# Will this change to a Trainium2 kernel pass its check?

The kernel runs 3 model parts in a row (internlm, longf, tinymoe) on the 8 cores of one Trainium2 chip. It is written with Tile and Bass and kept as a source tree under src/, which a build step joins into one file. The check builds it, runs it in the instruction-level simulator with the race detector on, and compares the outputs with a reference. The source before the change passes.

## The change

~~~diff
--- a/src/common/softmax.py
+++ b/src/common/softmax.py
@@ -1,8 +1,13 @@
 from src.common.matmul import accumulate
 from src.common.types import ACT, ALU, X
 SECOND = 10
+POOLED = (0, 3)
 def ring(k, name, u, n):
     return getattr(k.t, name if u < SECOND else name + "2")[:, u % 2, 0:n]
+def counted(u):
+    return sum((v in POOLED) == (u in POOLED) for v in range(u + 1))
+def weighed(k, engine, u):
+    engine.wait_ge(k.s.nw if u in POOLED else k.s.nm, counted(u))
 def scores_pe(k, u, s, parts, masks, free):
     pe = k.nc.tensor
     for sem, value in free:
@@ -17,22 +22,25 @@
 def exp_act(k, u, s, n):
     act = k.nc.scalar
     if u >= 2:
-        act.wait_ge(k.s.nm, u - 1)
+        weighed(k, act, u - 2)
     act.wait_ge(k.s.mx, u + 1)
     act.activation(ring(k, "p", u, n), s[:, 0:n], ACT.Exp, bias=k.t.stat[:, u, 0:1], accum_out=k.t.stat[:, u, 1:2]).then_inc(k.s.ex, 1)
-def weigh_dve(k, u, n):
-    dve = k.nc.vector
-    dve.wait_ge(k.s.ex, u + 1)
-    dve.reciprocal(k.t.stat[:, u, 2:3], k.t.stat[:, u, 1:2]).then_inc(k.s.rc, 1)
+def reciprocal_dve(k, u):
+    k.nc.vector.wait_ge(k.s.ex, u + 1)
+    k.nc.vector.reciprocal(k.t.stat[:, u, 2:3], k.t.stat[:, u, 1:2]).then_inc(k.s.rc, 1)
+def weigh(k, u, n):
+    engine, nm = (k.nc.gpsimd, k.s.nw) if u in POOLED else (k.nc.vector, k.s.nm)
+    if u not in POOLED:
+        reciprocal_dve(k, u)
     if u >= 2:
-        dve.wait_ge(k.s.pt, u - 1)
-    dve.wait_ge(k.s.rc, u + 1)
-    dve.tensor_scalar(ring(k, "pn", u, n), ring(k, "p", u, n), k.t.stat[:, u, 2:3], None, ALU.mult).then_inc(k.s.nm, 1)
+        engine.wait_ge(k.s.pt, u - 1)
+    engine.wait_ge(k.s.rc, u + 1)
+    engine.tensor_scalar(ring(k, "pn", u, n), ring(k, "p", u, n), k.t.stat[:, u, 2:3], None, ALU.mult).then_inc(nm, 1)
 def turn_pe(k, u, n, bank, free):
     pe = k.nc.tensor
     for sem, value in free:
         pe.wait_ge(sem, value)
-    pe.wait_ge(k.s.nm, u + 1)
+    weighed(k, pe, u)
     for lo in range(0, n, 128):
         last = pe.transpose(bank[:, lo : lo + 128], ring(k, "pn", u, n)[:, lo : lo + 128], k.t.ident)
     last.then_inc(k.s.pt, 1)
--- a/src/internlm/attend.py
+++ b/src/internlm/attend.py
@@ -28,10 +28,10 @@
 def exp_act(k, u):
     both(k.nc.scalar, u, k.s.mx)
     softmax.exp_act(k, u, where(k, u)[3], where(k, u)[2])
-def weigh_dve(k, u):
-    softmax.weigh_dve(k, u, where(k, u)[2])
+def weigh(k, u):
+    softmax.weigh(k, u, where(k, u)[2])
 def turn_pe(k, u):
-    free = [(k.s.ex, 9)] if u == 9 else [(k.s.te, u), (k.s.ke, 2 if u < GROUP else 3)]
+    free = [(k.s.ex, 9)] if u == 9 else [(k.s.te, u), (k.s.ke, min(u // GROUP + 2, 4))]
     softmax.turn_pe(k, u, where(k, u)[2], where(k, u)[4], free)
 def turned_act(k, u):
     softmax.turned(k, u, where(k, u)[2], where(k, u)[4], k.nc.scalar)
--- a/src/internlm/heads.py
+++ b/src/internlm/heads.py
@@ -1,12 +1,13 @@
 from src.common.types import ACT
 from src.internlm.config import SCALE, TILES
+LAST = TILES - 1
 def turned(k, i):
-    return k.bank16[4 if i < 3 else 1][:, 0:384].rearrange("e (h t) -> e h t", h=3)
+    return k.bank16[4 if i < LAST else 1][:, 0:384].rearrange("e (h t) -> e h t", h=3)
 def pe(k, i):
     pe, t = k.nc.tensor, k.t
-    if i == 2:
-        pe.wait_ge(k.s.te, 2)
-    if i == 3:
+    if 2 <= i < LAST:
+        pe.wait_ge(k.s.te, 2 * (i - 1))
+    if i == LAST:
         pe.wait_ge(k.s.xe, 2 * TILES)
     if i >= 1:
         pe.wait_ge(k.s.ke, i)
--- a/src/internlm/plan.py
+++ b/src/internlm/plan.py
@@ -14,7 +14,7 @@
     "x": (A, (128, 5, 2048), BF), "wq": (A + 20480, (128, 16, 256), BF), "wk": (A + 28672, (128, 16, 128), BF), "wv": (A + 32768, (128, 16, 128), BF),
     "wo": (W, (128, 16, 512), BF), "mixT": (W + 16384, (128, 2, 8, 2, 128), BF), "mixT0": (W + 24576, (128, 8, 2, 64), BF),
 }
-LOCAL = "idl con sq tx xe acc rp ra ve kt ke sc mx ex rc nm pt te pv me ob yb0 oo ys nt nv".split()
+LOCAL = "idl con sq tx xe acc rp ra ve kt ke sc mx ex rc nm nw pt te pv me ob yb0 oo ys nt nv".split()
 REMOTE = ["x1r0", "x1t0", "x1t1", "y0r"]
 SENT = ["x1s", "x1s0", "y0s"]
 def rows_of_x(k, i):
--- a/src/longf/attend.py
+++ b/src/longf/attend.py
@@ -21,8 +21,8 @@
     softmax.max_dve(k, u, scores_bank(k, u), where(u)[2])
 def exp_act(k, u):
     softmax.exp_act(k, u, scores_bank(k, u), where(u)[2])
-def weigh_dve(k, u):
-    softmax.weigh_dve(k, u, where(u)[2])
+def weigh(k, u):
+    softmax.weigh(k, u, where(u)[2])
 def turn_pe(k, u):
     softmax.turn_pe(k, u, where(u)[2], k.bank16[4 - 2 * (u % 2)], [(k.s.te, u - 1)])
 def turned_act(k, u):
--- a/src/order/attention.py
+++ b/src/order/attention.py
@@ -1,4 +1,4 @@
-from src.common import consts, warm
+from src.common import consts, softmax, warm
 from src.common.routes import IDS, rank
 from src.internlm import attend, gather, heads, norm, output, plan, project, turn
 from src.internlm.config import MATES
@@ -46,69 +46,70 @@
     attend.scores_pe(k, 0)
     attend.scores_pe(k, 1)
     project.pe(k, 2, 12, 16)
-    project.pe(k, 3, 0, 6)
+    project.pe(k, 3, 0, 4)
     attend.turn_pe(k, 0)
-    project.pe(k, 3, 6, 8)
+    project.pe(k, 3, 4, 6)
     attend.turn_pe(k, 1)
     attend.mix_pe(k, 0)
-    project.pe(k, 3, 8, 9)
+    project.pe(k, 3, 6, 9)
     heads.pe(k, 2)
     attend.mix_pe(k, 1)
     project.pe(k, 3, 9, 12)
     attend.scores_pe(k, 2)
     attend.scores_pe(k, 3)
     project.pe(k, 3, 12, 16)
+    attend.turn_pe(k, 2)
     turn.pe(k, 4)
-    attend.turn_pe(k, 2)
-    project.pe(k, 4, 0, 2)
     attend.turn_pe(k, 3)
     attend.mix_pe(k, 2)
     heads.pe(k, 3)
-    project.pe(k, 4, 2, 6)
     attend.mix_pe(k, 3)
     attend.scores_pe(k, 4)
     attend.scores_pe(k, 5)
-    project.pe(k, 4, 6, 11)
+    project.pe(k, 4, 0, 5)
+    attend.turn_pe(k, 4)
+    project.pe(k, 4, 5, 7)
+    attend.turn_pe(k, 5)
+    attend.mix_pe(k, 4)
+    project.pe(k, 4, 7, 8)
+    attend.mix_pe(k, 5)
     attend.scores_pe(k, 6)
     attend.scores_pe(k, 7)
-    attend.turn_pe(k, 4)
-    project.pe(k, 4, 11, 14)
-    attend.turn_pe(k, 5)
-    attend.mix_pe(k, 4)
-    project.pe(k, 4, 14, 16)
-    attend.mix_pe(k, 5)
+    project.pe(k, 4, 8, 16)
     by_half(k, k.nc.tensor, first_pe, second_pe)
 def first_pe(k):
     s = k.s
-    for b in range(2):
-        output.next_pe(k, 0, b, (s.ex, 6))
-    for u in (6, 7):
-        attend.turn_pe(k, u)
-        attend.mix_pe(k, u)
+    output.next_pe(k, 0, 0, (s.ex, 6))
+    attend.turn_pe(k, 6)
+    output.next_pe(k, 0, 1, (s.ex, 6))
+    attend.turn_pe(k, 7)
     heads.pe(k, 4)
+    attend.mix_pe(k, 6)
+    attend.mix_pe(k, 7)
     attend.scores_pe(k, 8)
     attend.scores_pe(k, 9)
     for b in range(2):
         output.next_pe(k, 1, b, (s.yb0, b + 1))
     attend.turn_pe(k, 8)
+    attend.turn_pe(k, 9)
     attend.mix_pe(k, 8)
-    attend.turn_pe(k, 9)
+    attend.mix_pe(k, 9)
     lproject.pe(k, 0, 0, (s.yb0, 4))
-    attend.mix_pe(k, 9)
     lproject.pe(k, 1, 1, (s.ex, 10))
 def second_pe(k):
     s = k.s
-    for u in (6, 7):
-        attend.turn_pe(k, u)
-        attend.mix_pe(k, u)
+    attend.turn_pe(k, 6)
+    attend.turn_pe(k, 7)
+    attend.mix_pe(k, 6)
+    attend.mix_pe(k, 7)
     heads.pe(k, 4)
     attend.scores_pe(k, 8)
     attend.scores_pe(k, 9)
     output.next_pe(k, 0, 0, (s.ex, 6))
     attend.turn_pe(k, 8)
+    attend.turn_pe(k, 9)
+    output.next_pe(k, 0, 1, (s.ex, 6))
     attend.mix_pe(k, 8)
-    output.next_pe(k, 0, 1, (s.ex, 6))
-    attend.turn_pe(k, 9)
     attend.mix_pe(k, 9)
     lproject.pe(k, 0, 1, (s.yb0, 2))
     output.next_pe(k, 1, 0, (s.ld, 1))
@@ -128,26 +129,26 @@
     attend.exp_act(k, 0)
     attend.exp_act(k, 1)
     norm.last_act(k)
+    attend.turned_act(k, 0)
     project.value_act(k, 2)
-    attend.turned_act(k, 0)
     attend.turned_act(k, 1)
     heads.act(k, 2)
     attend.exp_act(k, 2)
     attend.exp_act(k, 3)
+    attend.turned_act(k, 2)
     project.value_act(k, 3)
-    attend.turned_act(k, 2)
     attend.turned_act(k, 3)
     heads.act(k, 3)
     attend.exp_act(k, 4)
     attend.exp_act(k, 5)
     attend.turned_act(k, 4)
+    attend.turned_act(k, 5)
     attend.exp_act(k, 6)
     attend.exp_act(k, 7)
-    attend.turned_act(k, 5)
+    project.value_act(k, 4)
     attend.turned_act(k, 6)
     attend.turned_act(k, 7)
     heads.act(k, 4)
-    project.value_act(k, 4)
     attend.exp_act(k, 8)
     attend.exp_act(k, 9)
     attend.turned_act(k, 8)
@@ -171,31 +172,31 @@
     turn.dve(k, 3, 1)
     attend.max_dve(k, 0)
     attend.max_dve(k, 1)
+    softmax.reciprocal_dve(k, 0)
     project.products_dve(k, 2)
-    attend.weigh_dve(k, 0)
-    attend.weigh_dve(k, 1)
+    attend.weigh(k, 1)
     attend.mixed_dve(k, 0)
     attend.mixed_dve(k, 1)
     attend.max_dve(k, 2)
     attend.max_dve(k, 3)
+    attend.weigh(k, 2)
+    softmax.reciprocal_dve(k, 3)
     project.products_dve(k, 3)
     project.sums(k, 3, 1, k.nc.vector)
-    attend.weigh_dve(k, 2)
     turn.dve(k, 4, 0)
-    attend.weigh_dve(k, 3)
-    turn.dve(k, 4, 1)
     attend.mixed_dve(k, 2)
     attend.mixed_dve(k, 3)
     attend.max_dve(k, 4)
     attend.max_dve(k, 5)
-    attend.weigh_dve(k, 4)
+    attend.weigh(k, 4)
+    attend.weigh(k, 5)
+    turn.dve(k, 4, 1)
+    attend.mixed_dve(k, 4)
+    attend.mixed_dve(k, 5)
     attend.max_dve(k, 6)
     attend.max_dve(k, 7)
-    attend.weigh_dve(k, 5)
-    attend.mixed_dve(k, 4)
-    attend.weigh_dve(k, 6)
-    attend.weigh_dve(k, 7)
-    attend.mixed_dve(k, 5)
+    attend.weigh(k, 6)
+    attend.weigh(k, 7)
     project.products_dve(k, 4)
     project.sums(k, 4, 1, k.nc.vector)
     by_half(k, k.nc.vector, first_dve, second_dve)
@@ -207,9 +208,9 @@
     attend.max_dve(k, 8)
     attend.max_dve(k, 9)
     output.next_dve(k, 1, 0)
-    attend.weigh_dve(k, 8)
+    attend.weigh(k, 8)
     output.next_dve(k, 1, 1)
-    attend.weigh_dve(k, 9)
+    attend.weigh(k, 9)
     attend.mixed_dve(k, 8)
     lproject.dve(k, 0, 0)
     attend.mixed_dve(k, 9)
@@ -220,9 +221,9 @@
     attend.mixed_dve(k, 7)
     attend.max_dve(k, 8)
     attend.max_dve(k, 9)
-    attend.weigh_dve(k, 8)
+    attend.weigh(k, 8)
     output.next_dve(k, 0, 0)
-    attend.weigh_dve(k, 9)
+    attend.weigh(k, 9)
     attend.mixed_dve(k, 8)
     output.next_dve(k, 0, 1)
     attend.mixed_dve(k, 9)
@@ -233,11 +234,15 @@
     lproject.dve(k, 1, 0)
 def pool(k):
     consts.pool(k)
-    for i in range(3):
+    for i in range(2):
         for half in range(2):
             project.sums(k, i, half, k.nc.gpsimd)
     for arm in k.nc.gpsimd.switch_core_id(n=IDS):
+        attend.weigh(k, 0)
+        for half in range(2):
+            project.sums(k, 2, half, k.nc.gpsimd)
         gather.tile(k, arm, 1)
+        attend.weigh(k, 3)
         project.sums(k, 3, 0, k.nc.gpsimd)
         gather.tile(k, arm, 2)
         gather.tile(k, arm, 3)
--- a/src/order/longf.py
+++ b/src/order/longf.py
@@ -39,7 +39,7 @@
         (attend.exp_act if step == "x" else attend.turned_act)(k, u)
 def dve(k):
     gates.dve(k)
-    steps = {"m": attend.max_dve, "w": attend.weigh_dve, "o": attend.mixed_dve}
+    steps = {"m": attend.max_dve, "w": attend.weigh, "o": attend.mixed_dve}
     for step, u in zip("mmwmwowoommwmwowoo", (10, 11, 10, 12, 11, 10, 12, 11, 12, 13, 14, 13, 15, 14, 13, 15, 14, 15)):
         steps[step](k, u)
 def pool(k):
~~~

## Review

The diff reorders the tensor, scalar, vector and pool streams in src/order/attention.py and moves the weighing of units 0 and 3 to the pool engine. Starting from those hunks: what is the old order on the tensor engine up to line 92, including the parts the diff leaves out?

~~~text
$ cat -n src/order/attention.py | sed -n '14,92p'
14	    plan.load(k)
15	    k.here = k.nc.sync.partition_id() == 0
16	    plan.load_more(k)
17	    plan.load_output(k)
18	    plan.load_rest(k)
19	    heads_left = lplan.heads(k)
20	    for n in range(6):
21	        mplan.load_parts(k, 0, n, n + 1)
22	        for part in heads_left[3 * n // 2 : 3 * (n + 1) // 2]:
23	            k.stream.start(*part)
24	    mplan.load_small(k)
25	    lplan.load_small(k)
26	    k.stream.window = 2
27	def pe(k):
28	    warm.ones_pe(k, 8, 6)
29	    turn.pe(k, 0)
30	    warm.ones_pe(k, 14, 6)
31	    project.pe(k, 0, 0, 8, ("wk", "wv"))
32	    warm.ones_pe(k, 3, 6)
33	    turn.pe(k, 1)
34	    warm.ones_pe(k, 4, 6)
35	    project.pe(k, 0, 8, 16, ("wk", "wv"))
36	    project.pe(k, 1, 0, 16, ("wk", "wv"))
37	    project.pe(k, 0, 0, 16, ("wq",))
38	    turn.pe(k, 2)
39	    project.pe(k, 1, 0, 16, ("wq",))
40	    project.pe(k, 2, 0, 8)
41	    heads.pe(k, 0)
42	    turn.pe(k, 3)
43	    project.pe(k, 2, 8, 9)
44	    heads.pe(k, 1)
45	    project.pe(k, 2, 9, 12)
46	    attend.scores_pe(k, 0)
47	    attend.scores_pe(k, 1)
48	    project.pe(k, 2, 12, 16)
49	    project.pe(k, 3, 0, 6)
50	    attend.turn_pe(k, 0)
51	    project.pe(k, 3, 6, 8)
52	    attend.turn_pe(k, 1)
53	    attend.mix_pe(k, 0)
54	    project.pe(k, 3, 8, 9)
55	    heads.pe(k, 2)
56	    attend.mix_pe(k, 1)
57	    project.pe(k, 3, 9, 12)
58	    attend.scores_pe(k, 2)
59	    attend.scores_pe(k, 3)
60	    project.pe(k, 3, 12, 16)
61	    turn.pe(k, 4)
62	    attend.turn_pe(k, 2)
63	    project.pe(k, 4, 0, 2)
64	    attend.turn_pe(k, 3)
65	    attend.mix_pe(k, 2)
66	    heads.pe(k, 3)
67	    project.pe(k, 4, 2, 6)
68	    attend.mix_pe(k, 3)
69	    attend.scores_pe(k, 4)
70	    attend.scores_pe(k, 5)
71	    project.pe(k, 4, 6, 11)
72	    attend.scores_pe(k, 6)
73	    attend.scores_pe(k, 7)
74	    attend.turn_pe(k, 4)
75	    project.pe(k, 4, 11, 14)
76	    attend.turn_pe(k, 5)
77	    attend.mix_pe(k, 4)
78	    project.pe(k, 4, 14, 16)
79	    attend.mix_pe(k, 5)
80	    by_half(k, k.nc.tensor, first_pe, second_pe)
81	def first_pe(k):
82	    s = k.s
83	    for b in range(2):
84	        output.next_pe(k, 0, b, (s.ex, 6))
85	    for u in (6, 7):
86	        attend.turn_pe(k, u)
87	        attend.mix_pe(k, u)
88	    heads.pe(k, 4)
89	    attend.scores_pe(k, 8)
90	    attend.scores_pe(k, 9)
91	    for b in range(2):
92	        output.next_pe(k, 1, b, (s.yb0, b + 1))
~~~

turn.pe(k, 4) stood ahead of attend.turn_pe for unit 2, and now follows it. The diff also rewrites the wait list of turn_pe in src/internlm/attend.py. Which PSUM banks and semaphores do the scores, turned and mixed steps use?

~~~text
$ cat -n src/internlm/attend.py | sed -n '1,60p'
1	from src.common import softmax
2	from src.internlm.config import FIRST, GROUP, ORDER, TILES
3	def where(k, u):
4	    i, g = ORDER[u // GROUP], u % GROUP
5	    if i == 0:
6	        return i, g, 128, k.bank[0][:, 128 * g : 128 * g + 128], k.bank16[4]
7	    if i < TILES - 1:
8	        return i, g, 128 * (i + 1), k.bank[5 + g], k.bank16[4]
9	    two = k.every[:, 0:2] if g == 0 else k.every[:, 2:4]
10	    return i, g, 640, two.rearrange("p b n -> p (b n)"), k.bank16[1 if g else 4]
11	def both(engine, u, sem):
12	    if ORDER[u // GROUP] == 0:
13	        engine.wait_ge(sem, (u | 1) + 1)
14	def scores_pe(k, u):
15	    i, g, n, s, _ = where(k, u)
16	    free = [] if g else [(k.s.ke, i + 1)]
17	    if i == 0:
18	        free += [(k.s.xe, 2 * TILES)]
19	    elif i < TILES - 1:
20	        free += [(k.s.ex, u - 1)] if u >= GROUP else []
21	    else:
22	        free += [(k.s.ve, TILES)] if g else [(k.s.ex, u)]
23	    q, keys = k.t.qkT[:, g, 128 * i : 128 * i + 128], k.t.qkT[:, 2]
24	    softmax.scores_pe(k, u, s, [(q, keys[:, lo : min(lo + 512, n)], lo) for lo in range(0, n, 512)], [(k.t.causal, n - 128)], free)
25	def max_dve(k, u):
26	    both(k.nc.vector, u, k.s.sc)
27	    softmax.max_dve(k, u, where(k, u)[3], where(k, u)[2])
28	def exp_act(k, u):
29	    both(k.nc.scalar, u, k.s.mx)
30	    softmax.exp_act(k, u, where(k, u)[3], where(k, u)[2])
31	def weigh_dve(k, u):
32	    softmax.weigh_dve(k, u, where(k, u)[2])
33	def turn_pe(k, u):
34	    free = [(k.s.ex, 9)] if u == 9 else [(k.s.te, u), (k.s.ke, 2 if u < GROUP else 3)]
35	    softmax.turn_pe(k, u, where(k, u)[2], where(k, u)[4], free)
36	def turned_act(k, u):
37	    softmax.turned(k, u, where(k, u)[2], where(k, u)[4], k.nc.scalar)
38	def mix_pe(k, u):
39	    i = ORDER[u // GROUP]
40	    free = [(k.s.ve, i + 1), *([(k.s.me, u)] if u else [])]
41	    softmax.mix_pe(k, u, k.bank[7][:, 0:128], [k.t.v[:, j] for j in range(i + 1)], free)
42	def mixed_dve(k, u):
43	    i, g = ORDER[u // GROUP], u % GROUP
44	    mix, mine = k.bank[7][:, 0:128], k.t.mine[:, i]
45	    if i == 0:
46	        softmax.mixed(k, u, mix.rearrange("e (d t) -> e d t", t=FIRST), mine.rearrange("e (d h t) -> e h d t", h=GROUP, t=FIRST)[:, g], k.nc.vector)
47	    else:
48	        softmax.mixed(k, u, mix, mine[:, 128 * g : 128 * g + 128], k.nc.vector)
~~~

The lines showed bank16[4] as the turned bank for tiles before the last, bank 7 for mixes, and scores in bank 5+g, bank 0, every[:, 0:2] or every[:, 2:4]; ORDER is still unseen. The diff rewrites src/common/softmax.py. How do pn, p, p transposed and stat rotate, and which waits guard their reuse in turned, mix_pe and mixed?

~~~text
$ cat -n src/common/softmax.py | sed -n '1,66p'
1	from src.common.matmul import accumulate
2	from src.common.types import ACT, ALU, X
3	SECOND = 10
4	def ring(k, name, u, n):
5	    return getattr(k.t, name if u < SECOND else name + "2")[:, u % 2, 0:n]
6	def scores_pe(k, u, s, parts, masks, free):
7	    pe = k.nc.tensor
8	    for sem, value in free:
9	        pe.wait_ge(sem, value)
10	    todo = [(a, b, lo, True) for a, b, lo in parts] + [(k.t.ident, m, lo, False) for m, lo in masks]
11	    for n, (a, b, lo, new) in enumerate(todo):
12	        last = pe.matmul(s[:, lo : lo + b.shape[-1]], a, b, start=new, stop=n == len(todo) - 1, skip_group_check=True)
13	    last.then_inc(k.s.sc, 1)
14	def max_dve(k, u, s, n):
15	    k.nc.vector.wait_ge(k.s.sc, u + 1)
16	    k.nc.vector.tensor_reduce(k.t.stat[:, u, 0:1], s[:, 0:n], X, ALU.max, negate=True).then_inc(k.s.mx, 1)
17	def exp_act(k, u, s, n):
18	    act = k.nc.scalar
19	    if u >= 2:
20	        act.wait_ge(k.s.nm, u - 1)
21	    act.wait_ge(k.s.mx, u + 1)
22	    act.activation(ring(k, "p", u, n), s[:, 0:n], ACT.Exp, bias=k.t.stat[:, u, 0:1], accum_out=k.t.stat[:, u, 1:2]).then_inc(k.s.ex, 1)
23	def weigh_dve(k, u, n):
24	    dve = k.nc.vector
25	    dve.wait_ge(k.s.ex, u + 1)
26	    dve.reciprocal(k.t.stat[:, u, 2:3], k.t.stat[:, u, 1:2]).then_inc(k.s.rc, 1)
27	    if u >= 2:
28	        dve.wait_ge(k.s.pt, u - 1)
29	    dve.wait_ge(k.s.rc, u + 1)
30	    dve.tensor_scalar(ring(k, "pn", u, n), ring(k, "p", u, n), k.t.stat[:, u, 2:3], None, ALU.mult).then_inc(k.s.nm, 1)
31	def turn_pe(k, u, n, bank, free):
32	    pe = k.nc.tensor
33	    for sem, value in free:
34	        pe.wait_ge(sem, value)
35	    pe.wait_ge(k.s.nm, u + 1)
36	    for lo in range(0, n, 128):
37	        last = pe.transpose(bank[:, lo : lo + 128], ring(k, "pn", u, n)[:, lo : lo + 128], k.t.ident)
38	    last.then_inc(k.s.pt, 1)
39	def turned(k, u, n, bank, engine):
40	    if u >= 2:
41	        engine.wait_ge(k.s.pv, u - 1)
42	    engine.wait_ge(k.s.pt, u + 1)
43	    copy = engine.tensor_copy if engine is k.nc.vector else engine.copy
44	    copy(ring(k, "pT", u, n), bank[:, 0:n]).then_inc(k.s.te, 1)
45	def mix_pe(k, u, mix, values, free):
46	    pe = k.nc.tensor
47	    for sem, value in free:
48	        pe.wait_ge(sem, value)
49	    pe.wait_ge(k.s.te, u + 1)
50	    weights = ring(k, "pT", u, 128 * len(values))
51	    accumulate(pe, mix, ((v, weights[:, 128 * j : 128 * j + 128]) for j, v in enumerate(values))).then_inc(k.s.pv, 1)
52	def mixed(k, u, mix, dst, engine):
53	    engine.wait_ge(k.s.pv, u + 1)
54	    copy = engine.tensor_copy if engine is k.nc.vector else engine.copy
55	    copy(dst, mix).then_inc(k.s.me, 1)
~~~

The ring slots and waits were shown: p waits on weigh u-2, pn on pt, pT on pv. The diff moves turn.pe for tile 4 and the vector step turn.dve(k, 4, 1), and gives heads for tile 3 bank16[4]. Which lines in src use bank, bank16 or every, so that owners of each PSUM bank can be listed?

~~~text
$ grep -rnE 'bank16|\.bank\b|\.every|bank32|ORDER =|TILES =|GROUP =|FIRST =' src
src/tinymoe/gates.py:17:    pe.matmul(k.bank[7][:, 0 : EXPERTS * TOKENS], t.ones[0:TOKENS, :], t.diag.rearrange("t e u -> t (e u)"), start=True, stop=True).then_inc(s.gq, 1)
src/tinymoe/gates.py:21:    dve.tensor_copy(t.gb.rearrange("p e t -> p (e t)"), k.bank[7][:, 0 : EXPERTS * TOKENS]).then_inc(s.gp, 1)
src/tinymoe/down.py:4:    return k.bank[BANK[g]][:, 0 : 3 * TOKENS]
src/tinymoe/experts.py:5:    return k.bank[BANK[kind][e % 2]][:, 0 : BLOCKS * TOKENS]
src/tinymoe/reduce.py:21:    pe, t, y = k.nc.tensor, k.t, k.bank[5][0:TOKENS, 0:SLICE]
src/tinymoe/reduce.py:31:    k.nc.vector.tensor_copy(k.t.tb, k.bank[5][0:TOKENS, 0:SLICE]).then_inc(k.s.su, 1)
src/tinymoe/reduce.py:32:    k.nc.vector.tensor_copy(k.t.y2[:, 0:SLICE], k.bank[5][0:TOKENS, 0:SLICE]).then_inc(k.s.su, 1)
src/tinymoe/enter.py:20:    k.nc.tensor.matmul(k.bank[4][:, 388:389], k.t.pair, k.t.ln[:, 4:5], start=True, stop=True).then_inc(k.s.rq, 1)
src/tinymoe/enter.py:24:    root.act(k, rq, 2, k.bank[4][:, 388:389], t.ln[:, 5:6], t.ln[:, 6:7], 1.0 / HALF, t.eps6)
src/tinymoe/enter.py:32:            out = k.bank[7][32 * h : 32 * h + 32, ROWS * c : ROWS * c + ROWS]
src/tinymoe/enter.py:39:    return k.bank[4][0:64, 392 : 392 + ROWS]
src/tinymoe/enter.py:46:    k.nc.vector.tensor_copy(k.t.picked.rearrange("p c t -> p (c t)"), k.bank[7][0:64, 0 : ROWS * CHUNKS]).then_inc(k.s.hw, 1)
src/tinymoe/enter.py:69:        pe.matmul(k.bank[5 + r][:, 0 : ROWS * CHUNKS], t.rep[0:64, :], t.hx[:, r], start=True, stop=True).then_inc(s.hr, 1)
src/tinymoe/enter.py:75:        rows = k.bank[5 + r][:, 0 : ROWS * CHUNKS].rearrange("p (c t) -> p c t", c=CHUNKS)
src/main.py:27:            done[begun, 1] = [k.every, *(k.t.tensors[n] for n in sorted(k.t.used - set(outputs)))]
src/main.py:34:    k.bank, k.bank16, k.every = arena.banks(nc)
src/internlm/turn.py:13:            last = pe.transpose(k.bank16[b][:, 128 * c : 128 * c + 128], chunks[:, 8 * b + c], t.ident)
src/internlm/turn.py:23:    dve.tensor_tensor(t.hT[:, i % 2, 8 * b : 8 * b + 8], k.bank16[b].rearrange("p (c t) -> p c t", c=8), gain, ALU.mult).then_inc(k.s.xe, 1)
src/internlm/config.py:2:TILES = 5
src/internlm/config.py:4:GROUP = 2
src/internlm/config.py:7:ORDER = (1, 2, 3, 0, 4)
src/internlm/config.py:9:FIRST = 64
src/internlm/output.py:4:    return k.bank[5 + b][:, 0:128]
src/internlm/output.py:18:    return k.bank[1][:, 256 * (b - 2) : 256 * (b - 1)]
src/internlm/output.py:33:    return k.bank[1][:, 0 : FIRST * BLOCKS].rearrange("p (b t) -> p b t", t=FIRST)
src/internlm/output.py:46:    k.nc.vector.tensor_copy(k.t.yT[:, :, 2:4], k.bank[1].rearrange("p (b j t) -> p j b t", b=2, j=OWN)).then_inc(k.s.ys, 1)
src/internlm/project.py:7:    pe, t, acc = k.nc.tensor, k.t, k.bank[2 + i % 2]
src/internlm/project.py:29:    heads = k.bank[2 + i % 2][:, 0:384].rearrange("t (h e) -> t h e", h=3)
src/internlm/project.py:45:    a.activation(t.v[:, i], k.bank[2 + i % 2][:, 384:512], ACT.Copy, scale=t.rms[:, i : i + 1]).then_inc(k.s.ve, 1)
src/internlm/attend.py:6:        return i, g, 128, k.bank[0][:, 128 * g : 128 * g + 128], k.bank16[4]
src/internlm/attend.py:8:        return i, g, 128 * (i + 1), k.bank[5 + g], k.bank16[4]
src/internlm/attend.py:9:    two = k.every[:, 0:2] if g == 0 else k.every[:, 2:4]
src/internlm/attend.py:10:    return i, g, 640, two.rearrange("p b n -> p (b n)"), k.bank16[1 if g else 4]
src/internlm/attend.py:41:    softmax.mix_pe(k, u, k.bank[7][:, 0:128], [k.t.v[:, j] for j in range(i + 1)], free)
src/internlm/attend.py:44:    mix, mine = k.bank[7][:, 0:128], k.t.mine[:, i]
src/internlm/deliver.py:12:            last = pe.transpose(k.bank16[bank][0:rows, 128 * m : 128 * m + 128], part, t.ident)
src/internlm/deliver.py:17:    a.copy(t.yn.rearrange("t j n -> t (j n)"), k.bank16[6]).then_inc(s.nv, 1)
src/internlm/deliver.py:20:    a.copy(t.yn0, k.bank16[7][0:FIRST, 0 : 128 * BLOCKS]).then_inc(s.nv, 1)
src/internlm/heads.py:4:    return k.bank16[4 if i < 3 else 1][:, 0:384].rearrange("e (h t) -> e h t", h=3)
src/common/warm.py:5:        k.nc.tensor.matmul(k.bank[bank], k.t.ones, rows, start=True, stop=True)
(57 lines in all)
~~~

The grep showed turn on bank16[0] and bank16[1], project on bank[2 + i % 2], output on bank[5 + b] and bank[1], and ORDER (1, 2, 3, 0, 4). In src/internlm/turn.py, which waits guard both halves of tile 4 and hT, now that turn.pe and turn.dve for it have moved?

~~~text
$ cat -n src/internlm/turn.py | sed -n '1,24p'
1	from src.common.types import ALU
2	from src.internlm.config import CHUNKS
3	def pe(k, i):
4	    pe, t = k.nc.tensor, k.t
5	    if i == 0:
6	        pe.wait_ge(k.s.idl, 16)
7	    k.stream.wait(pe, f"x{i}")
8	    chunks = t.x[:, i].rearrange("t (p c) -> t c p", c=CHUNKS)
9	    for b in range(2):
10	        if i >= 1:
11	            pe.wait_ge(k.s.xe, 2 * (i - 1) + b + 1)
12	        for c in range(8):
13	            last = pe.transpose(k.bank16[b][:, 128 * c : 128 * c + 128], chunks[:, 8 * b + c], t.ident)
14	        last.then_inc(k.s.tx, 1)
15	def dve(k, i, b):
16	    dve, t = k.nc.vector, k.t
17	    if i == 0 and b == 0:
18	        k.stream.wait(dve, "gain")
19	    if i >= 2:
20	        dve.wait_ge(k.s.acc, i - 1)
21	    dve.wait_ge(k.s.tx, 2 * i + b + 1)
22	    gain = t.gain[:, 8 * b : 8 * b + 8].unsqueeze(2).to_broadcast([128, 8, 128])
23	    dve.tensor_tensor(t.hT[:, i % 2, 8 * b : 8 * b + 8], k.bank16[b].rearrange("p (c t) -> p c t", c=8), gain, ALU.mult).then_inc(k.s.xe, 1)
~~~

The diff hunk for src/internlm/heads.py changes its bank choice and waits. It is still open which counts of te, xe and ke protect each turned bank. Which instruction raises ke, which semaphores does heads.pe wait on, and does heads.act read the bank before raising ke?

~~~text
$ cat -n src/internlm/heads.py | sed -n '1,32p'
1	from src.common.types import ACT
2	from src.internlm.config import SCALE, TILES
3	def turned(k, i):
4	    return k.bank16[4 if i < 3 else 1][:, 0:384].rearrange("e (h t) -> e h t", h=3)
5	def pe(k, i):
6	    pe, t = k.nc.tensor, k.t
7	    if i == 2:
8	        pe.wait_ge(k.s.te, 2)
9	    if i == 3:
10	        pe.wait_ge(k.s.xe, 2 * TILES)
11	    if i >= 1:
12	        pe.wait_ge(k.s.ke, i)
13	    pe.wait_ge(k.s.ra, 2 * (i + 1))
14	    for h in range(3):
15	        last = pe.transpose(turned(k, i)[:, h], t.qk[:, i % 2, h], t.ident)
16	    last.then_inc(k.s.kt, 1)
17	def act(k, i):
18	    a, t = k.nc.scalar, k.t
19	    a.wait_ge(k.s.kt, i + 1)
20	    rows = turned(k, i)
21	    a.activation(t.qkT[:, 0:2, 128 * i : 128 * i + 128], rows[:, 0:2], ACT.Copy, scale=SCALE)
22	    a.copy(t.qkT[:, 2, 128 * i : 128 * i + 128], rows[:, 2]).then_inc(k.s.ke, 1)
~~~

Turn waits xe 7 and 8 per half and acc 3; heads.act raises ke last, after the reads, and heads.pe waits on ra. Open hazards: bank 4 and bank 1 ownership, ra counts with two incrementing engines, qk and product rings, pool order. Which waits do products_dve, sums and value_act in src/internlm/project.py carry?

~~~text
$ cat -n src/internlm/project.py | sed -n '1,62p'
1	from src.common.types import ACT, ALU
2	from src.internlm.config import CHUNKS
3	from src.internlm.norm import there
4	COLUMNS = {"wk": (256, 384), "wv": (384, 512), "wq": (0, 256)}
5	ALL = ("wk", "wv", "wq")
6	def pe(k, i, lo, hi, parts=ALL):
7	    pe, t, acc = k.nc.tensor, k.t, k.bank[2 + i % 2]
8	    if lo == 0 and i >= 2:
9	        pe.wait_ge(k.s.rp, i - 1)
10	        pe.wait_ge(k.s.ve, i - 1)
11	    for c in range(lo, hi):
12	        if c % 8 == 0:
13	            pe.wait_ge(k.s.xe, 2 * i + c // 8 + 1)
14	            for w in parts if i == 0 else ():
15	                k.stream.wait_part(pe, w, c // 8)
16	        for w in parts:
17	            a, b = COLUMNS[w]
18	            last = pe.matmul(acc[:, a:b], t.hT[:, i % 2, c], getattr(t, w)[:, c], start=c == 0 and w == "wk", stop=c == CHUNKS - 1, skip_group_check=True)
19	    if hi == CHUNKS and "wq" in parts:
20	        last.then_inc(k.s.acc, 1)
21	def products_dve(k, i):
22	    dve, t = k.nc.vector, k.t
23	    if i == 0:
24	        k.stream.wait(dve, "turn")
25	    if i >= 2:
26	        dve.wait_ge(k.s.ra, 2 * (i - 1))
27	    dve.wait_ge(k.s.sq, there(i))
28	    dve.wait_ge(k.s.acc, i + 1)
29	    heads = k.bank[2 + i % 2][:, 0:384].rearrange("t (h e) -> t h e", h=3)
30	    lo, hi = heads[:, :, 0:64], heads[:, :, 64:128]
31	    cos, sin = (t.cs[:, n, i].unsqueeze(1).to_broadcast([128, 3, 64]) for n in range(2))
32	    for n, (part, turn) in enumerate(((lo, cos), (hi, sin), (hi, cos), (lo, sin))):
33	        last = dve.scalar_tensor_tensor(t.rot[:, i % 2, n], part, t.rms[:, i : i + 1], turn, ALU.mult, ALU.mult)
34	    last.then_inc(k.s.rp, 1)
35	def sums(k, i, half, engine):
36	    if i >= 2:
37	        engine.wait_ge(k.s.kt, i - 1)
38	    engine.wait_ge(k.s.rp, i + 1)
39	    rot, qk = k.t.rot[:, i % 2], k.t.qk[:, i % 2]
40	    engine.tensor_tensor(qk[:, :, 64 * half : 64 * half + 64], rot[:, 2 * half], rot[:, 2 * half + 1], ALU.add if half else ALU.subtract).then_inc(k.s.ra, 1)
41	def value_act(k, i):
42	    a, t = k.nc.scalar, k.t
43	    a.wait_ge(k.s.sq, there(i))
44	    a.wait_ge(k.s.rp, i + 1)
45	    a.activation(t.v[:, i], k.bank[2 + i % 2][:, 384:512], ACT.Copy, scale=t.rms[:, i : i + 1]).then_inc(k.s.ve, 1)
~~~

The lines gave the project, products and sums waits: rp, ve, xe, acc, ra, sq, kt. heads.pe(k, 4) now precedes mixes 6 and 7 on the tensor engine in the first half, so a pool queue waiting on those mixes could block. From the pool hunk: what stands around project.sums for tile 4 on the pool, and what order do first_dve and second_dve have?

~~~text
$ cat -n src/order/attention.py | sed -n '190,269p'
190	    attend.max_dve(k, 5)
191	    attend.weigh_dve(k, 4)
192	    attend.max_dve(k, 6)
193	    attend.max_dve(k, 7)
194	    attend.weigh_dve(k, 5)
195	    attend.mixed_dve(k, 4)
196	    attend.weigh_dve(k, 6)
197	    attend.weigh_dve(k, 7)
198	    attend.mixed_dve(k, 5)
199	    project.products_dve(k, 4)
200	    project.sums(k, 4, 1, k.nc.vector)
201	    by_half(k, k.nc.vector, first_dve, second_dve)
202	def first_dve(k):
203	    output.next_dve(k, 0, 0)
204	    output.next_dve(k, 0, 1)
205	    attend.mixed_dve(k, 6)
206	    attend.mixed_dve(k, 7)
207	    attend.max_dve(k, 8)
208	    attend.max_dve(k, 9)
209	    output.next_dve(k, 1, 0)
210	    attend.weigh_dve(k, 8)
211	    output.next_dve(k, 1, 1)
212	    attend.weigh_dve(k, 9)
213	    attend.mixed_dve(k, 8)
214	    lproject.dve(k, 0, 0)
215	    attend.mixed_dve(k, 9)
216	    gates.diagonal_dve(k)
217	    lproject.dve(k, 1, 1)
218	def second_dve(k):
219	    attend.mixed_dve(k, 6)
220	    attend.mixed_dve(k, 7)
221	    attend.max_dve(k, 8)
222	    attend.max_dve(k, 9)
223	    attend.weigh_dve(k, 8)
224	    output.next_dve(k, 0, 0)
225	    attend.weigh_dve(k, 9)
226	    attend.mixed_dve(k, 8)
227	    output.next_dve(k, 0, 1)
228	    attend.mixed_dve(k, 9)
229	    lproject.dve(k, 0, 1)
230	    gates.diagonal_dve(k)
231	    output.next_dve(k, 1, 0)
232	    output.next_dve(k, 1, 1)
233	    lproject.dve(k, 1, 0)
234	def pool(k):
235	    consts.pool(k)
236	    for i in range(3):
237	        for half in range(2):
238	            project.sums(k, i, half, k.nc.gpsimd)
239	    for arm in k.nc.gpsimd.switch_core_id(n=IDS):
240	        gather.tile(k, arm, 1)
241	        project.sums(k, 3, 0, k.nc.gpsimd)
242	        gather.tile(k, arm, 2)
243	        gather.tile(k, arm, 3)
244	        project.sums(k, 4, 0, k.nc.gpsimd)
245	        lproject.join_pool(k)
246	        (first_pool if rank(arm) < MATES else second_pool)(k, arm)
247	        handover.own(k, arm)
248	def first_pool(k, arm):
249	    handover.block(k, arm, 0, 0)
250	    handover.block(k, arm, 0, 1)
251	    gather.first(k, arm)
252	    handover.block(k, arm, 1, 0)
253	    handover.block(k, arm, 1, 1)
254	    gather.tile(k, arm, 4)
255	    handover.halo(k, arm, 2)
256	def second_pool(k, arm):
257	    gather.first(k, arm)
258	    handover.block(k, arm, 0, 0)
259	    handover.block(k, arm, 0, 1)
260	    gather.tile(k, arm, 4)
261	    handover.halo(k, arm, 1)
262	    handover.block(k, arm, 1, 0)
263	    handover.block(k, arm, 1, 1)
264	PROGRAMS = (consts.act, sp, pool, pe, act, dve)
~~~

Pool keeps tile 4's sums ahead of gather.first, so heads.pe(k, 4) moving before mixes 6 and 7 does not wait on those mixes through that line. In the first half lproject.pe(k, 0, 0) now follows mix 9. What does the rest of first_pe hold, and what does the scalar stream's tail hold between turned 8 and turned 9?

~~~text
$ cat -n src/order/attention.py | sed -n '92,171p'
92	        output.next_pe(k, 1, b, (s.yb0, b + 1))
93	    attend.turn_pe(k, 8)
94	    attend.mix_pe(k, 8)
95	    attend.turn_pe(k, 9)
96	    lproject.pe(k, 0, 0, (s.yb0, 4))
97	    attend.mix_pe(k, 9)
98	    lproject.pe(k, 1, 1, (s.ex, 10))
99	def second_pe(k):
100	    s = k.s
101	    for u in (6, 7):
102	        attend.turn_pe(k, u)
103	        attend.mix_pe(k, u)
104	    heads.pe(k, 4)
105	    attend.scores_pe(k, 8)
106	    attend.scores_pe(k, 9)
107	    output.next_pe(k, 0, 0, (s.ex, 6))
108	    attend.turn_pe(k, 8)
109	    attend.mix_pe(k, 8)
110	    output.next_pe(k, 0, 1, (s.ex, 6))
111	    attend.turn_pe(k, 9)
112	    attend.mix_pe(k, 9)
113	    lproject.pe(k, 0, 1, (s.yb0, 2))
114	    output.next_pe(k, 1, 0, (s.ld, 1))
115	    output.next_pe(k, 1, 1, (s.la, 1))
116	    lproject.pe(k, 1, 0, (s.ex, 10))
117	def act(k):
118	    k.nc.scalar.preload_act_table_set("natural_log_exp_and_others")
119	    for i in range(3):
120	        norm.act(k, i)
121	    project.value_act(k, 0)
122	    norm.act(k, 3)
123	    heads.act(k, 0)
124	    project.value_act(k, 1)
125	    norm.half_act(k, 0)
126	    heads.act(k, 1)
127	    norm.half_act(k, 1)
128	    attend.exp_act(k, 0)
129	    attend.exp_act(k, 1)
130	    norm.last_act(k)
131	    project.value_act(k, 2)
132	    attend.turned_act(k, 0)
133	    attend.turned_act(k, 1)
134	    heads.act(k, 2)
135	    attend.exp_act(k, 2)
136	    attend.exp_act(k, 3)
137	    project.value_act(k, 3)
138	    attend.turned_act(k, 2)
139	    attend.turned_act(k, 3)
140	    heads.act(k, 3)
141	    attend.exp_act(k, 4)
142	    attend.exp_act(k, 5)
143	    attend.turned_act(k, 4)
144	    attend.exp_act(k, 6)
145	    attend.exp_act(k, 7)
146	    attend.turned_act(k, 5)
147	    attend.turned_act(k, 6)
148	    attend.turned_act(k, 7)
149	    heads.act(k, 4)
150	    project.value_act(k, 4)
151	    attend.exp_act(k, 8)
152	    attend.exp_act(k, 9)
153	    attend.turned_act(k, 8)
154	    attend.turned_act(k, 9)
155	    by_half(k, k.nc.scalar, first_act, second_act)
156	def first_act(k):
157	    lproject.act(k, 0, 0)
158	    lproject.act(k, 1, 1)
159	def second_act(k):
160	    lproject.act(k, 0, 1)
161	    lproject.act(k, 1, 0)
162	def dve(k):
163	    for i in range(2):
164	        for b in range(2):
165	            turn.dve(k, i, b)
166	    project.products_dve(k, 0)
167	    turn.dve(k, 2, 0)
168	    turn.dve(k, 2, 1)
169	    project.products_dve(k, 1)
170	    turn.dve(k, 3, 0)
171	    turn.dve(k, 3, 1)
~~~

The scalar tail holds turned 8 then turned 9 with nothing between, so mix 9 ahead of lproject.pe is not held there. Still open: readers of nm, ex or pt elsewhere that count weighings, and memory that the plan frees by them. From the LOCAL list in the diff: where in src do nm, nw, rc, ke, kt and pt appear?

~~~text
$ grep -rnE '\bnm\b|\bnw\b|\brc\b|\bke\b|\bkt\b|LOCAL|alloc_sem|sem_clear|\.clear\(|\bs\.pt\b|"pt"|"pn"|"p"|"stat"|"ex"|s\.acc\b' src
src/tinymoe/plan.py:16:LOCAL = "gp gq rq xs hp hw hr hs mg mu sl sb hd dw yy pd pa sm su".split()
src/tinymoe/plan.py:24:    zone_a = [(s.tx, 2 * TILES), (s.sq, there(TILES - 1)), (s.acc, TILES)]
src/main.py:19:    k.t.used.clear()
src/main.py:36:    sems = {n: tc.alloc_semaphore(n, fresh=True) for n in internlm.REMOTE + longf.REMOTE + tinymoe.REMOTE}
src/main.py:37:    sems |= {n: tc.alloc_semaphore(n) for n in internlm.LOCAL + longf.LOCAL + tinymoe.LOCAL + internlm.SENT + longf.SENT + tinymoe.SENT}
src/main.py:38:    sems |= {n: tc.alloc_semaphore(n) for n in schedule.SEMAPHORES}
src/internlm/turn.py:20:        dve.wait_ge(k.s.acc, i - 1)
src/internlm/project.py:20:        last.then_inc(k.s.acc, 1)
src/internlm/project.py:28:    dve.wait_ge(k.s.acc, i + 1)
src/internlm/project.py:37:        engine.wait_ge(k.s.kt, i - 1)
src/internlm/plan.py:8:    "lnv": (R1 + 1376, (128, 8), F32), "stat": (R1 + 1408, (128, 16, 4), F32), "rot": (R1 + 1664, (128, 2, 4, 3, 64), F32),
src/internlm/plan.py:10:    "p": (R1 + 22656, (128, 2, 640), BF), "pn": (R1 + 25216, (128, 2, 640), BF), "pT": (R1 + 27776, (128, 2, 640), BF),
src/internlm/plan.py:17:LOCAL = "idl con sq tx xe acc rp ra ve kt ke sc mx ex rc nm pt te pv me ob yb0 oo ys nt nv".split()
src/internlm/attend.py:16:    free = [] if g else [(k.s.ke, i + 1)]
src/internlm/attend.py:34:    free = [(k.s.ex, 9)] if u == 9 else [(k.s.te, u), (k.s.ke, 2 if u < GROUP else 3)]
src/internlm/heads.py:12:        pe.wait_ge(k.s.ke, i)
src/internlm/heads.py:16:    last.then_inc(k.s.kt, 1)
src/internlm/heads.py:19:    a.wait_ge(k.s.kt, i + 1)
src/internlm/heads.py:22:    a.copy(t.qkT[:, 2, 128 * i : 128 * i + 128], rows[:, 2]).then_inc(k.s.ke, 1)
src/common/stream.py:5:        self.nc, self.ring = nc, [tc.alloc_semaphore(f"ring{n}") for n in range(RING)]
src/common/softmax.py:20:        act.wait_ge(k.s.nm, u - 1)
src/common/softmax.py:22:    act.activation(ring(k, "p", u, n), s[:, 0:n], ACT.Exp, bias=k.t.stat[:, u, 0:1], accum_out=k.t.stat[:, u, 1:2]).then_inc(k.s.ex, 1)
src/common/softmax.py:26:    dve.reciprocal(k.t.stat[:, u, 2:3], k.t.stat[:, u, 1:2]).then_inc(k.s.rc, 1)
src/common/softmax.py:28:        dve.wait_ge(k.s.pt, u - 1)
src/common/softmax.py:29:    dve.wait_ge(k.s.rc, u + 1)
src/common/softmax.py:30:    dve.tensor_scalar(ring(k, "pn", u, n), ring(k, "p", u, n), k.t.stat[:, u, 2:3], None, ALU.mult).then_inc(k.s.nm, 1)
src/common/softmax.py:35:    pe.wait_ge(k.s.nm, u + 1)
src/common/softmax.py:37:        last = pe.transpose(bank[:, lo : lo + 128], ring(k, "pn", u, n)[:, lo : lo + 128], k.t.ident)
src/common/softmax.py:38:    last.then_inc(k.s.pt, 1)
src/common/softmax.py:42:    engine.wait_ge(k.s.pt, u + 1)
src/longf/handover.py:4:from src.longf.config import HALO, LOCAL_TILE, LOCAL_TOKEN, MATES, PARTS, X_IN, X_OUT
src/longf/handover.py:8:    l, m, lo = LOCAL_TILE[me // MATES][tile_of(me // MATES, j)], me % MATES, 64 * (me % 2)
src/longf/handover.py:22:    l, lo = divmod(LOCAL_TOKEN[me], 128)
src/longf/config.py:12:LOCAL_TILE = ({1: 0, 2: 1}, {4: 0, 3: 1})
src/longf/config.py:13:LOCAL_TOKEN = (0, 64, 128, 192, 128, 192, 0, 64)
src/longf/plan.py:17:LOCAL = "lk lq ld la xl wj lo st pr rs ct xb xf xt xv up ge dn dc dd zz yb".split()
src/longf/scatter.py:3:from src.longf.config import FIRST_UNIT, HEADS, LOCAL_TOKEN, MATES, UNITS
src/longf/scatter.py:10:            heads, lo = [(h, HEADS * (me % MATES) + h) for h in range(HEADS)], LOCAL_TOKEN[peer]
~~~

The name list showed nm waited on in exp_act and turn_pe only among the printed matches, and plan gives p, pn and pT bytes apart from one another. On the pool, weighing 3 now stands behind gather.tile(k, arm, 1) from the diff. In src/internlm/gather.py, what does tile wait for, and could that need mix 2 or later?

~~~text
$ cat -n src/internlm/gather.py | sed -n '1,50p'
1	from src.common.exchange import send_all
2	from src.common.routes import NEAR, order, rank
3	from src.internlm.config import FIRST, GROUP, MATES, MIX0_OUT, ORDER, OWN
4	def done(k, i):
5	    k.nc.gpsimd.wait_ge(k.s.me, GROUP * (ORDER.index(i) + 1))
6	def tile(k, arm, i):
7	    g, t, s, me = k.nc.gpsimd, k.t, k.s, rank(arm)
8	    done(k, i)
9	    die, j = divmod(i - 1, OWN)
10	    to = t.mixT[:, j, me].rearrange("e h t -> e (h t)")
11	    send_all(g, arm, {peer: [(to, t.mine[:, i], 0)] for peer in order(me) if peer // MATES == die}, getattr(s, f"x1t{j}"), s.x1s)
12	def first(k, arm):
13	    g, t, s, me = k.nc.gpsimd, k.t, k.s, rank(arm)
14	    done(k, 0)
15	    to, mine = t.mixT0[:, me].rearrange("e h t -> e (h t)"), t.mine[:, 0].rearrange("e (d n) -> e d n", n=GROUP * FIRST)
16	    send_all(g, arm, {peer: [(to, mine[:, peer // MATES], 0)] for peer in order(me)}, s.x1r0, s.x1s0, NEAR, 8)
17	def sent_first(k, engine):
18	    engine.wait_ge(k.s.x1s0, MIX0_OUT)
~~~

gather.tile waits me at 2 for tile 1, 4 for tile 2 and 6 for tile 3, all raised before heads.pe(k, 4). Still unread is output.next_pe, which the diff moves between turns 6 and 7 and between turn 9 and mix 8. In src/internlm/output.py, which bank, waits and increments do next_pe and next_dve carry?

~~~text
$ cat -n src/internlm/output.py | sed -n '1,50p'
1	from src.common.matmul import accumulate
2	from src.internlm.config import BLOCKS, CHUNKS, FIRST, MIX0_IN, MIX_IN, OWN, UNITS, block
3	def next_bank(k, b):
4	    return k.bank[5 + b][:, 0:128]
5	def next_pe(k, j, b, free):
6	    pe, t, s = k.nc.tensor, k.t, k.s
7	    if j == b == 0:
8	        k.stream.wait(pe, "xo", "wo_next", "wo_rest")
9	    pe.wait_ge(*free)
10	    pe.matmul(next_bank(k, b), block(t.xo[:, j], b), t.ident, start=True, stop=False, skip_group_check=True)
11	    if b == 0:
12	        pe.wait_ge(getattr(s, f"x1t{j}"), MIX_IN)
13	    accumulate(pe, next_bank(k, b), ((block(t.wo[:, c], b), t.mixT[:, j, c // 2, c % 2]) for c in range(CHUNKS)), new=False).then_inc(s.ob, 1)
14	def next_dve(k, j, b):
15	    k.nc.vector.wait_ge(k.s.ob, 2 * j + b + 1)
16	    k.nc.vector.tensor_copy(k.t.yT[:, j, b], next_bank(k, b)).then_inc(k.s.yb0, 1)
17	def rest_block(k, b):
18	    return k.bank[1][:, 256 * (b - 2) : 256 * (b - 1)]
19	def rest_begin_pe(k):
20	    pe, t = k.nc.tensor, k.t
21	    pe.wait_ge(k.s.te, UNITS)
22	    for b in (2, 3):
23	        for j in range(OWN):
24	            out = rest_block(k, b)[:, 128 * j : 128 * j + 128]
25	            pe.matmul(out, block(t.xo[:, j], b), t.ident, start=b == 2 and j == 0, stop=False, skip_group_check=True)
26	def rest_pe(k, b, first, end):
27	    t = k.t
28	    pairs = ((block(t.wo[:, c], b), t.mixT[:, :, c // 2, c % 2]) for c in range(first, end))
29	    last = accumulate(k.nc.tensor, rest_block(k, b), pairs, new=False, done=end == CHUNKS)
30	    if b == BLOCKS - 1 and end == CHUNKS:
31	        last.then_inc(k.s.oo, 1)
32	def first_blocks(k):
33	    return k.bank[1][:, 0 : FIRST * BLOCKS].rearrange("p (b t) -> p b t", t=FIRST)
34	def first_pe(k, lo, hi):
35	    pe, t, s, y = k.nc.tensor, k.t, k.s, first_blocks(k)
36	    if lo == 0:
37	        pe.wait_ge(s.ys, 1)
38	        pe.wait_ge(s.x1r0, MIX0_IN)
39	    for b in range(lo, hi):
40	        pe.matmul(y[:, b], block(t.xo0, b), t.ident[0:FIRST, 0:FIRST], start=b == 0, stop=False, skip_group_check=True)
41	        last = accumulate(pe, y[:, b], ((block(t.wo[:, c], b), t.mixT0[:, c // 2, c % 2]) for c in range(CHUNKS)), new=False)
42	    if hi == BLOCKS:
43	        last.then_inc(s.oo, 1)
44	def rest_dve(k):
45	    k.nc.vector.wait_ge(k.s.oo, 1)
46	    k.nc.vector.tensor_copy(k.t.yT[:, :, 2:4], k.bank[1].rearrange("p (b j t) -> p j b t", b=2, j=OWN)).then_inc(k.s.ys, 1)
47	def first_dve(k):
48	    k.nc.vector.wait_ge(k.s.oo, 2)
49	    k.nc.vector.tensor_copy(k.t.yT0, first_blocks(k)).then_inc(k.s.ys, 1)
~~~

output.py lines 3 to 17 answered: next_pe writes bank 5 + b behind its passed wait, waits x1t0 or x1t1 only for b == 0, and raises ob; next_dve waits ob in block order. The moved next_pe steps therefore share no bank with turns 6 to 9 or mixes.

## Verdict

1. The change weighs units 0 and 3 on the pool under nw, reorders engines and moves heads 3 to bank 4.
2. Counts: softmax.py ordered p, pn and transposes by nm. Now nm rises on vector, nw on pool; counted(u) matches each order. Reciprocals 0, 1, 2, 3 keep rc ordered, and exp_act u waits for weighing u-2.
3. Bank 4: heads 3 waits te 4, after turned 3; turns 4 to 8 wait ke 4, raised after heads.act 3 read it (heads.py 21-22). Turn 2 waits ke 3.
4. Bank 1: heads 4 waits xe 10, after turn.dve(4, 1) (turn.py 23). Scores 8 waits ke 5; turn 9 waits ex 9.
5. ra has two incrementing engines: vector's sums(3, 1) follows mixed 1, hence mix 1, hence heads 2 and its ra 6. sums(4, 1) follows mixed 4, hence heads 3.
6. The heaviest risk is deadlock. Pool weighing 3 follows gather.tile 1, which needs me 2, raised before max 2. Turn 3 can then run. turn.dve(4, 1) follows weighings 4 and 5, which need scores 5, ahead of project 4. heads 4 needs sums(4, 0), behind gather.tile 3 at me 6, raised by mixed 5; gather.first comes later. Weighing 9 precedes mixed 8, so turn 9 may precede mix 8.
7. The moved next_pe steps use bank 5 + b after ex 6.
8. Open, unread: the semaphore limit, pool tensor_scalar rules, send_all and lproject's banks; each is likely harmless.

Forecast: passes.

## The check

~~~text
tile_stack_internlm_longf_tinymoe.py: 44 modules, 1794 lines
Relative error of output 0 in the simulator: 3.439e-03
Relative error of output 1 in the simulator: 5.690e-03
Relative error of output 2 in the simulator: 6.907e-03
1 passed
~~~

## What the pass rests on

The changed kernel passed with three outputs within 6.907e-03. On the lines read, ke at turn 4 repeats scores 4 and xe 10 at heads 4 repeats project 4, so the te wait for tile 3 in src/internlm/heads.py carries most. Does the check fail when heads 3 alone loses it?

For tile 3, heads.pe waits for te 4, so turned_act for unit 3 has copied its 384 columns out of bank16[4] before heads.pe writes columns 0 to 383 of that bank. Without the wait, the earlier tensor-engine waits reach only te 3 through mix 2, while ra 8 and ke 3 do not follow that copy. The scalar engine's read and the tensor engine's overwrite are then unordered, and the race detector should report a RaceCondition on PSUM bank 4.

~~~diff
--- a/src/internlm/heads.py
+++ b/src/internlm/heads.py
@@ -5,7 +5,7 @@
     return k.bank16[4 if i < LAST else 1][:, 0:384].rearrange("e (h t) -> e h t", h=3)
 def pe(k, i):
     pe, t = k.nc.tensor, k.t
-    if 2 <= i < LAST:
+    if i == 2:
         pe.wait_ge(k.s.te, 2 * (i - 1))
     if i == LAST:
         pe.wait_ge(k.s.xe, 2 * TILES)
~~~

~~~text
tile_stack_internlm_longf_tinymoe.py: 44 modules, 1794 lines
E   concourse.bass_interp.WorkerRaceCondition: Worker process crashed during simulation: 1 (exit code 1), 2 (exit code 1), 3 (exit code 1), 4 (exit code 1), 5 (exit code 1), 6 (exit code 1), 7 (exit code 1), 8 (exit code 1)
E   Worker 1 raised bass_rust.PsumBankConflict: PSUM bank conflict (core 0): Activation READ(banks) and the earlier PE WRITE(banks) both use PSUM bank 4, partitions 0-31, and nothing orders them: the earlier instruction is PE instruction #338 and engine Activation is only synchronized with PE instructions through #332. Two engines may not access one 2048-byte PSUM bank within the same 32-partition quadrant at the same time, reads included and whether or not their bytes overlap (here partitions 0-127 on PE and 0-127 on Activation): the bank is one single-ported RAM per partition and the hardware does not arbitrate. On trn2 the NEFF runs to completion and NRT reports TRAINIUM_NC_ERROR_TYPE_PSUM_COLLISION (NRT_EXEC_COMPLETED_WITH_ERR, code 1004), a colliding read can return corrupted data and a colliding Activation or DVE write is mostly dropped; measured for every pairing of a PE write, an Activation read or write and a DVE read or write in one block, clean across quadrants and across banks. Order the two with a semaphore wait, or put them on different banks. (neuron-cc's scheduler fen
E   Prior Instruction I-11622 :  PE Matmult out=[dt.bfloat16@banks_set+4352:[[8192, 128], [1, 128]]] in=[dt.bfloat16@timed_kernel/ident_94_set:[[128, 128], [1, 128]], dt.bfloat16@timed_kernel/qk_114_set+640:[[768, 128], [1, 128]]] start_tensor_calc=True stop_tensor_calc=True is_transpose=True tile_size=(128, 128) tile_position=(0, 0)  update:S[kt]++1 layer=timed_kernel
E   Current Instruction I-40600 : ACT TensorCopy wait:S[pt]>=4 out=[dt.bfloat16@timed_kernel/pT_120_set+640:[[1280, 128], [1, 384]]] in=[dt.bfloat16@banks_set+4096:[[8192, 128], [1, 384]]]  update:S[te]++1 layer=timed_kernel
E   Prior WRITE AP: PhysicalAccessPattern(ap=[[8192, 128], [1, 128]], offset=4352, dtype=dt.bfloat16, dynamic_ap_info=None, memref='banks', memsetref='banks_set', shape_register=None, bass_ap=None)
E   Current READ AP: PhysicalAccessPattern(ap=[[8192, 128], [1, 384]], offset=4096, dtype=dt.bfloat16, dynamic_ap_info=None, memref='banks', memsetref='banks_set', shape_register=None, bass_ap=None)
E   Prior Instruction Traceback:
E     File "test_sim_stack_internlm_longf_tinymoe.py", line 1161, in test_tile_stack_internlm_longf_tinymoe
E       _rtest()
E     File "test_sim_stack_internlm_longf_tinymoe.py", line 867, in test_tile_stack_internlm_longf_tinymoe
E       _ret = tile_stack_internlm_longf_tinymoe_kernel(tc, ins, outs)
E     File "src/main.py:45, in tile_stack_internlm_longf_tinymoe_kernel
E       section(k, name, programs, begun and getattr(k.s, begun), {n: getattr(k.s, sem) for n, sem in outputs.items()})
E     File "src/main.py:25, in section
E       program(k)
E     File "src/order/attention.py:65, in order_attention__pe
E       internlm_heads__pe(k, 3)
E     File "src/internlm/heads.py:16, in internlm_heads__pe
E       last = pe.transpose(internlm_heads__turned(k, i)[:, h], t.qk[:, i % 2, h], t.ident)
E   Current Instruction Traceback:
E     File "test_sim_stack_internlm_longf_tinymoe.py", line 1161, in test_tile_stack_internlm_longf_tinymoe
E       _rtest()
E     File "test_sim_stack_internlm_longf_tinymoe.py", line 867, in test_tile_stack_internlm_longf_tinymoe
E       _ret = tile_stack_internlm_longf_tinymoe_kernel(tc, ins, outs)
E     File "src/main.py:45, in tile_stack_internlm_longf_tinymoe_kernel
E       section(k, name, programs, begun and getattr(k.s, begun), {n: getattr(k.s, sem) for n, sem in outputs.items()})
E     File "src/main.py:25, in section
E       program(k)
E     File "src/order/attention.py:140, in order_attention__act
E       internlm_attend__turned_act(k, 3)
E     File "src/internlm/attend.py:37, in internlm_attend__turned_act
E       common_softmax__turned(k, u, internlm_attend__where(k, u)[2], internlm_attend__where(k, u)[4], k.nc.scalar)
E     File "src/common/softmax.py:52, in common_softmax__turned
E       copy(common_softmax__ring(k, "pT", u, n), bank[:, 0:n]).then_inc(k.s.te, 1)
E   (The other workers' errors are in this exception's `raised`, and on stderr.)
1 failed
~~~

## Why

The change moves heads.pe for tile 3 from bank16[1] to bank16[4] in src/internlm/heads.py and makes it wait for te 4, the count that softmax.turned reaches with unit 3's copy out of that bank. The changed kernel passed. With that wait alone removed all eight workers failed, and worker 1 reported a PsumBankConflict in PSUM bank 4: the tensor engine's transpose of heads.pe for tile 3 against the scalar engine's copy in turned for unit 3, with nothing ordering them. The runs do not isolate the other parts, such as the nm and nw counts or the reordered queues.

In these runs, heads.pe writing bank16[4] after turn_pe had used it held with a te wait covering the preceding turned copies, and failed when tile 3 lost that wait.

Read before the verdict: src/order/attention.py:14-92, src/internlm/attend.py:1-60, src/common/softmax.py:1-66, src/internlm/turn.py:1-24, src/internlm/heads.py:1-32, src/internlm/project.py:1-62, src/order/attention.py:190-269, src/order/attention.py:92-171, src/internlm/gather.py:1-50, src/internlm/output.py:1-50.
